# Will this change to a Trainium2 kernel pass its check?

The kernel runs 3 model parts in a row (dcn, ernie, nllbd) on the 8 cores of one Trainium2 chip. It is written with Tile and Bass and kept as a source tree under src/, which a build step joins into one file. The check builds it, runs it in the instruction-level simulator with the race detector on, and compares the outputs with a reference. The source before the change passes.

## The change

~~~diff
--- a/src/common/kit.py
+++ b/src/common/kit.py
@@ -17,7 +17,7 @@
         self.model.bank_of = self.arena.bank_of
         self.flags: set[str] = set()
         self.chain = None
-        self.left: dict[str, float] = {}
+        self.ranks: dict[str, int] = {}
         self.stream, self.pipeline = Stream(self, loads), Pipeline(self)
         self.sb, self.ring = self.arena.sb, self.arena.ring
         self.exchanges: dict[str, float] = {}
@@ -35,7 +35,7 @@
         self.log.append((stage, self.model.now))
         self.stream.pump()
     def stage(self, name: str, groups):
-        self.chain.left = self.left.get(name, self.chain.left)
+        self.chain.rank = self.ranks.get(name, self.chain.rank)
         self.enter(name)
         yield from groups
         self.flags.add(name)
--- a/src/common/weave.py
+++ b/src/common/weave.py
@@ -9,9 +9,8 @@
         except StopIteration as end:
             return end.value
 class Chain:
-    def __init__(self, name: str, groups):
-        self.name, self.groups, self.done, self.group = name, groups, False, None
-        self.left = 0.0
+    def __init__(self, name: str, groups, rank: int):
+        self.name, self.groups, self.rank, self.done, self.group = name, groups, rank, False, None
     def trace(self) -> None:
         self.group = next(self.groups, None)
         self.done = self.group is None
@@ -28,13 +27,13 @@
     for chain in chains:
         trace(chain)
     while any(not c.done for c in chains):
-        waiting = sorted(((c.start(model, kit.flags), -c.left, i) for i, c in enumerate(chains) if not c.done))
-        start, left, i = waiting[0]
+        waiting = sorted(((c.start(model, kit.flags), -c.rank, i) for i, c in enumerate(chains) if not c.done))
+        start, rank, i = waiting[0]
         chain = chains[i]
         assert start < float("inf"), [(c.name, c.group) for c in chains]
         engine, *rest = chain.group
         if engine != AFTER:
-            rivals = [w for w in waiting if w[1] < left and chains[w[2]].group[0] != AFTER]
+            rivals = [w for w in waiting if w[1] < rank and chains[w[2]].group[0] != AFTER]
             for other_start, _, j in sorted(rivals, key=lambda w: w[1]):
                 patience = min(PATIENCE, rest[0]) if chains[j].group[0] == engine else SAME
                 if other_start < start + patience:
--- a/src/plan.py
+++ b/src/plan.py
@@ -6,21 +6,21 @@
 from src.nllbd import plan as nllbd
 LONG = [
     ("dcn.in", 0, 8), ("dcn.c0", 8, 13), ("dcn.d1", 12, 22), ("dcn.d2", 21, 36), ("dcn.c1", 25, 36),
-    ("dcn.d3", 35, 40), ("dcn.c2", 39, 52), ("ernie.norm", 51, 63), ("nllbd.mem", 60, 66), ("ernie.qkv.a", 63, 75),
-    ("ernie.attn.a", 72, 79), ("ernie.o.a", 76, 82), ("ernie.x1.a", 79, 94), ("ernie.up.a", 91, 117),
-    ("ernie.down.a", 114, 123), ("ernie.out.a", 120, 134), ("nllbd.in", 131, 146), ("nllbd.qkv", 143, 156),
-    ("nllbd.attn", 153, 160), ("nllbd.o", 157, 170), ("nllbd.cq", 167, 178), ("nllbd.cattn", 175, 183),
-    ("nllbd.co", 180, 195), ("nllbd.up", 192, 201), ("nllbd.down", 198, 203), ("nllbd.out", 200, 206),
-    ("end", 205, 206),
+    ("dcn.d3", 35, 40), ("dcn.c2", 39, 52), ("ernie.norm", 51, 63), ("nllbd.mem", 60, 66), ("ernie.qkv.a", 63, 79),
+    ("ernie.attn.a", 76, 87), ("ernie.o.a", 84, 92), ("ernie.x1.a", 89, 101), ("ernie.up.a", 98, 125),
+    ("ernie.down.a", 122, 131), ("ernie.out.a", 128, 138), ("nllbd.in", 135, 155), ("nllbd.qkv", 152, 157),
+    ("nllbd.attn", 154, 160), ("nllbd.o", 157, 169), ("nllbd.cq", 166, 174), ("nllbd.cattn", 171, 179),
+    ("nllbd.co", 176, 189), ("nllbd.up", 186, 194), ("nllbd.down", 191, 199), ("nllbd.out", 196, 217),
+    ("end", 204, 217),
 ]
 HEAVY = [
-    ("ernie.attn.e", 74, 88), ("ernie.attn.b", 85, 104), ("ernie.attn.c", 101, 119), ("ernie.x1.b", 116, 132),
-    ("ernie.x1.c", 129, 165), ("ernie.out.b", 162, 189), ("ernie.out.c", 186, 208), ("end.fill", 205, 206),
+    ("ernie.attn.e", 69, 84), ("ernie.attn.b", 81, 116), ("ernie.attn.c", 113, 131), ("ernie.x1.b", 128, 140),
+    ("ernie.x1.c", 137, 183), ("ernie.out.b", 180, 207), ("ernie.out.c", 204, 207), ("end.fill", 204, 217),
 ]
 LIGHT = [
-    ("nllbd.ckv", 83, 84), ("ernie.qkv.e", 63, 77), ("ernie.qkv.b", 74, 97), ("ernie.qkv.c", 94, 104),
-    ("ernie.o.b", 101, 119), ("ernie.o.c", 116, 132), ("ernie.up.b", 129, 155), ("ernie.down.b", 152, 165),
-    ("ernie.up.c", 162, 176), ("ernie.down.c", 173, 206),
+    ("nllbd.ckv", 81, 82), ("ernie.qkv.e", 63, 72), ("ernie.qkv.b", 69, 92), ("ernie.qkv.c", 89, 116),
+    ("ernie.o.b", 113, 131), ("ernie.o.c", 128, 140), ("ernie.up.b", 137, 174), ("ernie.down.b", 171, 183),
+    ("ernie.up.c", 180, 203), ("ernie.down.c", 200, 217),
 ]
 STAGES = [Stage(*s, chain) for chain, stages in enumerate((LONG, HEAVY, LIGHT)) for s in stages]
 FIRST, LAST = "dcn.in", "end"
--- a/src/schedule.py
+++ b/src/schedule.py
@@ -21,13 +21,10 @@
     "ernie.hT.all.a": 8.5, "ernie.osum.in.a": 6.0, "ernie.h2T.all.a": 6.0, "ernie.part.in.a": 5.0,
     "nllbd.in": 5.0, "nllbd.mix.own": 4.5, "nllbd.mix.cross": 4.5, "nllbd.part.in": 4.0,
 }
-LEFT = {
-    "ernie.norm": 200, "nllbd.mem": 90, "ernie.qkv.a": 100, "ernie.attn.a": 99, "ernie.o.a": 98, "ernie.x1.a": 78, "ernie.up.a": 70,
-    "ernie.out.a": 60, "nllbd.in": 56, "nllbd.qkv": 48, "nllbd.attn": 46, "nllbd.o": 38, "nllbd.cq": 33, "nllbd.cattn": 30,
-    "nllbd.co": 22, "nllbd.up": 18, "nllbd.down": 14, "nllbd.out": 7,
-    "ernie.attn.e": 95, "ernie.attn.b": 94, "ernie.attn.c": 85, "ernie.x1.b": 75, "ernie.x1.c": 60, "ernie.out.b": 20, "ernie.out.c": 14,
-    "nllbd.ckv": 40, "ernie.qkv.e": 96, "ernie.qkv.b": 97, "ernie.qkv.c": 90, "ernie.o.b": 84, "ernie.o.c": 72, "ernie.up.b": 54,
-    "ernie.down.b": 44, "ernie.up.c": 38, "ernie.down.c": 30,
+RANKS = {
+    **{f"ernie.{name}": 8 for name in ("attn.e", "attn.b", "attn.c", "x1.b", "x1.c", "out.b", "out.c")},
+    **{f"ernie.{name}": 6 for name in ("qkv.e", "qkv.b", "qkv.c", "o.b", "o.c")},
+    **{name: 3 for name in ("nllbd.ckv", "ernie.up.b", "ernie.down.b", "ernie.up.c", "ernie.down.c")},
 }
 def run(tc, ins, outs) -> None:
     with tc.sbuf_pool(name="sbuf", bufs=1) as sbuf, tc.psum_pool(name="psum", bufs=1) as psum, tc.manual_schedule():
@@ -38,13 +35,11 @@
         with exchange.opened(kit, landings) as kit.net:
             dcn(kit)
             kit.exchanges, kit.outputs = EXCHANGES, make_outputs(kit)
-            kit.left = LEFT
-            weave(kit, [Chain("long", long_chain(kit)), Chain("heavy", heavy_chain(kit)), Chain("light", light_chain(kit))])
+            kit.ranks = RANKS
+            weave(kit, [Chain("long", long_chain(kit), 5), Chain("heavy", heavy_chain(kit), 8), Chain("light", light_chain(kit), 6)])
             kit.enter("end.fill")
-            kit.outputs["out1.c"].send()
-            kit.outputs["out1.c"].own()
+            kit.outputs["out1.c"].finish(fence=True)
             nllbd_leave.finish(kit)
-            kit.outputs["out1.c"].finish(fence=True)
         kit.enter("end")
         print("LOG", kit.model.free[PE], [(n, round(t, 1)) for n, t in kit.log])
 def make_outputs(kit) -> dict:
@@ -136,6 +131,7 @@
 def heavy_chain(kit):
     low, stage, landed = kit.ring(0, 3), kit.stage, kit.net.landed
     rings = kit.ring(0, 2), kit.ring(2, 1), kit.ring(2, 1)
+    yield AFTER, "ernie.qkv.a"
     yield AFTER, "ernie.qkv.e"
     yield from stage("ernie.attn.e", attention.attend(kit, "e", (1,), *rings))
     yield AFTER, "ernie.qkv.b"
@@ -155,6 +151,9 @@
     for name in ("out1.e", "out1.b"):
         kit.outputs[name].finish()
     yield from stage("ernie.out.c", ernie_leave.run(kit, low, C))
+    yield POOL, 0.1
+    kit.outputs["out1.c"].send()
+    kit.outputs["out1.c"].own()
 def light_chain(kit):
     ring, stage, landed = kit.ring(3, 3), kit.stage, kit.net.landed
     yield AFTER, "nllbd.mem"
~~~

## Review

The diff replaces LEFT by RANKS, moves the send and own of out1.c into heavy_chain, and adds a yield AFTER "ernie.qkv.a" there. What do the chains in src/schedule.py do around these hunks, and which stages use which ring banks and which finish calls?

~~~text
$ cat -n src/schedule.py | sed -n '28,107p'
28	    "ernie.attn.e": 95, "ernie.attn.b": 94, "ernie.attn.c": 85, "ernie.x1.b": 75, "ernie.x1.c": 60, "ernie.out.b": 20, "ernie.out.c": 14,
29	    "nllbd.ckv": 40, "ernie.qkv.e": 96, "ernie.qkv.b": 97, "ernie.qkv.c": 90, "ernie.o.b": 84, "ernie.o.c": 72, "ernie.up.b": 54,
30	    "ernie.down.b": 44, "ernie.up.c": 38, "ernie.down.c": 30,
31	}
32	def run(tc, ins, outs) -> None:
33	    with tc.sbuf_pool(name="sbuf", bufs=1) as sbuf, tc.psum_pool(name="psum", bufs=1) as psum, tc.manual_schedule():
34	        kit = Kit(tc, ins, outs, sbuf, psum, plan.STAGES, plan.slots(), plan.loads())
35	        kit.vec = Vectors(kit, plan.GROUPS)
36	        landings = {name: kit.sb(name)[:] for name in plan.LANDINGS}
37	        landings |= {name: outputs.landing(kit, name, *sizes) for name, sizes in OUTPUTS.items()}
38	        with exchange.opened(kit, landings) as kit.net:
39	            dcn(kit)
40	            kit.exchanges, kit.outputs = EXCHANGES, make_outputs(kit)
41	            kit.left = LEFT
42	            weave(kit, [Chain("long", long_chain(kit)), Chain("heavy", heavy_chain(kit)), Chain("light", light_chain(kit))])
43	            kit.enter("end.fill")
44	            kit.outputs["out1.c"].send()
45	            kit.outputs["out1.c"].own()
46	            nllbd_leave.finish(kit)
47	            kit.outputs["out1.c"].finish(fence=True)
48	        kit.enter("end")
49	        print("LOG", kit.model.free[PE], [(n, round(t, 1)) for n, t in kit.log])
50	def make_outputs(kit) -> dict:
51	    y0, ya, yb, yc = (kit.sb(name) for name in ("dcn.y", "ernie.y.a", "ernie.y.b", "ernie.y.c"))
52	    half, out = SHARE // 2, lambda name, *args, **more: outputs.Output(kit, name, *args, **more)
53	    every = [
54	        out("out0", y0[:], 0, 0, blocks=4, pieces=4),
55	        out("out1.a", ya[:], 1, 0, part=(1, 2)),
56	        out("out1.e", yb[:half, :], 1, 0, part=(0, 2)),
57	        out("out1.b", yb[half:, :], 1, 1),
58	        out("out1.c", yc[:], 1, 2),
59	    ]
60	    return {o.name: o for o in every}
61	def dcn(kit) -> None:
62	    consts.make(kit)
63	    dcn_enter.load(kit)
64	    kit.enter("dcn.in")
65	    warm(kit, 38)
66	    turns = kit.ring(2, 4)
67	    dcn_enter.turned(kit, turns, 0)
68	    kit.enter("dcn.c0")
69	    tiles = cross.start(kit, kit.ring(0, 2))
70	    dcn_enter.turned(kit, turns, 1)
71	    dcn_enter.own_channels(kit)
72	    kit.vec.turn("dcn.cols", kit.ring(6, 1))
73	    cross.run(kit, 0, tiles)
74	    kit.enter("dcn.d1")
75	    deep.first(kit, kit.ring(2, 4))
76	    kit.enter("dcn.d2")
77	    sums = deep.start_second(kit, kit.ring(2, 2))
78	    kit.enter("dcn.c1")
79	    cross.run(kit, 1, pairs.banks(kit.ring(0, 2), 4))
80	    deep.second(kit, sums)
81	    kit.enter("dcn.d3")
82	    sums = deep.last(kit, kit.ring(4, 4))
83	    kit.enter("dcn.c2")
84	    tail.cross(kit, kit.ring(0, 4))
85	    tail.norm(kit)
86	    rope.double(kit)
87	    warm(kit, 22)
88	    kit.vec.turn("ernie.cols", kit.ring(3, 1))
89	    kit.model.reset()
90	    tail.finish(kit, sums)
91	def long_chain(kit):
92	    high, stage, landed = kit.ring(6, 2), kit.stage, kit.net.landed
93	    y0, y1a = kit.outputs["out0"], kit.outputs["out1.a"]
94	    kit.hooks = {
95	        "ernie.osum.in.a": [lambda: ernie_enter.gather(kit, 2)],
96	        "ernie.h2T.all.a": [lambda: y0.send(1)],
97	        "nllbd.in": [lambda: y0.send(1)],
98	        "nllbd.mix.own": [lambda: y0.send(2), lambda: y1a.send(1)],
99	    }
100	    yield from stage("ernie.norm", ernie_enter.run(kit, kit.ring(0, 4)))
101	    yield from rope.tables(kit, kit.ring(2, 2))
102	    yield PE, 0.2
103	    kit.vec.turn("nllbd.turned", kit.ring(7, 1))
104	    yield from stage("nllbd.mem", memory.turned(kit, kit.ring(0, 2)))
105	    yield from stage("ernie.qkv.a", qkv.run(kit, high, QUERIES["a"]))
106	    yield from stage("ernie.attn.a", attention.attend(kit, "a", (0,), high, high, high))
107	    yield from stage("ernie.o.a", oproj.run(kit, high, A))
~~~

The lines printed end inside long_chain; heavy_chain, which two hunks alter, and light_chain follow in src/schedule.py. What order of stages, AFTER flags and rings do the three chains set before the change?

~~~text
$ cat -n src/schedule.py | sed -n '108,185p'
108	    yield from stage("ernie.x1.a", oproj.norm(kit, high, A))
109	    yield PE, 0.2
110	    kit.vec.turn("nllbd.norms", high)
111	    yield from stage("ernie.up.a", mlp.up(kit, high, A))
112	    yield from stage("ernie.down.a", mlp.down(kit, high, A))
113	    y0.own()
114	    yield from stage("ernie.out.a", ernie_leave.run(kit, high, A))
115	    yield from stage("nllbd.in", nllbd_enter.send(kit))
116	    yield from nllbd_enter.begin(kit)
117	    yield from narrow.norm(kit, high, kit.sb("nllbd.in"), "a", parts=2)
118	    yield from stage("nllbd.qkv", narrow.qkv(kit, high))
119	    yield from stage("nllbd.attn", attend.own(kit, high))
120	    banks = yield from residual.begin(kit, high, "o")
121	    yield from stage("nllbd.o", residual.run(kit, banks, "o", kit.sb("nllbd.in")))
122	    yield from stage("nllbd.cq", narrow.norm(kit, high, kit.sb("nllbd.x"), "c"))
123	    yield from narrow.cross_q(kit, high)
124	    yield AFTER, "nllbd.ckv"
125	    yield from stage("nllbd.cattn", attend.cross(kit, high))
126	    banks = yield from residual.begin(kit, high, "co")
127	    yield from stage("nllbd.co", residual.run(kit, banks, "co", kit.sb("nllbd.x")))
128	    yield from stage("nllbd.up", narrow.norm(kit, high, kit.sb("nllbd.x"), "m"))
129	    yield from nllbd_mlp.up(kit, high)
130	    yield from stage("nllbd.down", nllbd_mlp.down(kit, high))
131	    y0.finish()
132	    y1a.own()
133	    y1a.finish()
134	    ps = yield from nllbd_leave.begin(kit, high)
135	    yield from stage("nllbd.out", nllbd_leave.run(kit, ps))
136	def heavy_chain(kit):
137	    low, stage, landed = kit.ring(0, 3), kit.stage, kit.net.landed
138	    rings = kit.ring(0, 2), kit.ring(2, 1), kit.ring(2, 1)
139	    yield AFTER, "ernie.qkv.e"
140	    yield from stage("ernie.attn.e", attention.attend(kit, "e", (1,), *rings))
141	    yield AFTER, "ernie.qkv.b"
142	    yield from stage("ernie.attn.b", attention.attend(kit, "b", (2, 3), *rings))
143	    yield AFTER, "ernie.qkv.c"
144	    yield from stage("ernie.attn.c", attention.attend(kit, "c", (4, 5), *rings))
145	    for c in (B, C):
146	        yield from landed(f"ernie.osum.in.{c.name}")
147	        yield from stage(f"ernie.x1.{c.name}", oproj.norm(kit, low, c))
148	    yield from landed("ernie.part.in.b")
149	    yield from stage("ernie.out.b", ernie_leave.run(kit, low, B))
150	    for name in ("out1.e", "out1.b"):
151	        yield POOL, 0.1
152	        kit.outputs[name].send()
153	        kit.outputs[name].own()
154	    yield from landed("ernie.part.in.c")
155	    for name in ("out1.e", "out1.b"):
156	        kit.outputs[name].finish()
157	    yield from stage("ernie.out.c", ernie_leave.run(kit, low, C))
158	def light_chain(kit):
159	    ring, stage, landed = kit.ring(3, 3), kit.stage, kit.net.landed
160	    yield AFTER, "nllbd.mem"
161	    yield from stage("ernie.qkv.e", qkv.run(kit, ring, QUERIES["e"]))
162	    for name in "bc":
163	        yield from landed(f"ernie.hT.all.{name}")
164	        yield from stage(f"ernie.qkv.{name}", qkv.run(kit, ring, QUERIES[name]))
165	        if name == "b":
166	            yield from stage("nllbd.ckv", memory.products(kit, ring))
167	    for c in (B, C):
168	        yield AFTER, f"ernie.attn.{c.name}"
169	        yield from stage(f"ernie.o.{c.name}", oproj.run(kit, ring, c))
170	    for c in (B, C):
171	        yield from landed(f"ernie.h2T.all.{c.name}")
172	        yield from stage(f"ernie.up.{c.name}", mlp.up(kit, ring, c))
173	        yield from stage(f"ernie.down.{c.name}", mlp.down(kit, ring, c))
~~~

The chains in src/schedule.py show heavy on banks 0 to 2, light on ring(3, 3) and long on ring(6, 2) from ernie.qkv.a on, after other rings in its first stages; these lines show the order of stages and not the placement of tiles. The diff alters the stage tables of src/plan.py, which run hands to Kit as plan.STAGES; which files and definitions use slots, stages, the plan's starts and ends, and the flags?

~~~text
$ grep -rnE 'STAGES|Stage\(|def slots|def loads|bank_of|\.left\b|LEFT|\.flags|release|\.chain\b|class |\.enter\(|\.begins|\.ends' src
src/ernie/config.py:13:class Chunk:
src/ernie/config.py:29:class Queries:
src/ernie/plan.py:54:def slots() -> list[Slot]:
src/ernie/plan.py:80:def loads():
src/nllbd/plan.py:12:def slots() -> list[Slot]:
src/nllbd/plan.py:48:def loads():
src/schedule.py:24:LEFT = {
src/schedule.py:34:        kit = Kit(tc, ins, outs, sbuf, psum, plan.STAGES, plan.slots(), plan.loads())
src/schedule.py:41:            kit.left = LEFT
src/schedule.py:43:            kit.enter("end.fill")
src/schedule.py:48:        kit.enter("end")
src/schedule.py:64:    kit.enter("dcn.in")
src/schedule.py:68:    kit.enter("dcn.c0")
src/schedule.py:74:    kit.enter("dcn.d1")
src/schedule.py:76:    kit.enter("dcn.d2")
src/schedule.py:78:    kit.enter("dcn.c1")
src/schedule.py:81:    kit.enter("dcn.d3")
src/schedule.py:83:    kit.enter("dcn.c2")
src/dcn/plan.py:18:def slots() -> list[Slot]:
src/dcn/plan.py:62:def loads() -> dict[str, list[Load]]:
src/common/model.py:16:class Emptied:
src/common/model.py:21:class Model:
src/common/model.py:23:        self.bank_of: dict[str, int] = {}
src/common/model.py:38:        if name in self.bank_of:
src/common/model.py:39:            base = self.bank_of[name] * BANK
src/common/model.py:99:class Engine:
src/common/model.py:121:class Timed:
src/common/kit.py:8:class Kit:
src/common/kit.py:17:        self.model.bank_of = self.arena.bank_of
src/common/kit.py:18:        self.flags: set[str] = set()
src/common/kit.py:19:        self.chain = None
src/common/kit.py:20:        self.left: dict[str, float] = {}
src/common/kit.py:38:        self.chain.left = self.left.get(name, self.chain.left)
src/common/kit.py:39:        self.enter(name)
src/common/kit.py:41:        self.flags.add(name)
src/common/outputs.py:6:class Output:
src/common/arena.py:6:class Stage:
src/common/arena.py:12:class Slot:
src/common/arena.py:38:        if dies.chain == born.chain:
src/common/arena.py:56:class Ring:
(63 lines in all)
~~~

The chain lines left open how the tracer picks among chains. The second file of the diff is src/common/weave.py: what does weave do with the sort key and with AFTER?

~~~text
$ cat -n src/common/weave.py | sed -n '1,60p'
1	from src.common.model import is_ap
2	AFTER = "after"
3	PATIENCE = 0.3
4	SAME = 0.12
5	def straight(groups):
6	    while True:
7	        try:
8	            next(groups)
9	        except StopIteration as end:
10	            return end.value
11	class Chain:
12	    def __init__(self, name: str, groups):
13	        self.name, self.groups, self.done, self.group = name, groups, False, None
14	        self.left = 0.0
15	    def trace(self) -> None:
16	        self.group = next(self.groups, None)
17	        self.done = self.group is None
18	    def start(self, model, flags: set) -> float:
19	        engine, *rest = self.group
20	        if engine == AFTER:
21	            return 0.0 if rest[0] in flags else float("inf")
22	        return max([model.free[engine]] + [model.when_written(x) if is_ap(x) else x.when_free(model) for x in rest[1:]])
23	def weave(kit, chains: list[Chain]) -> None:
24	    model = kit.model
25	    def trace(chain: Chain) -> None:
26	        kit.chain = chain
27	        chain.trace()
28	    for chain in chains:
29	        trace(chain)
30	    while any(not c.done for c in chains):
31	        waiting = sorted(((c.start(model, kit.flags), -c.left, i) for i, c in enumerate(chains) if not c.done))
32	        start, left, i = waiting[0]
33	        chain = chains[i]
34	        assert start < float("inf"), [(c.name, c.group) for c in chains]
35	        engine, *rest = chain.group
36	        if engine != AFTER:
37	            rivals = [w for w in waiting if w[1] < left and chains[w[2]].group[0] != AFTER]
38	            for other_start, _, j in sorted(rivals, key=lambda w: w[1]):
39	                patience = min(PATIENCE, rest[0]) if chains[j].group[0] == engine else SAME
40	                if other_start < start + patience:
41	                    start, chain = other_start, chains[j]
42	                    break
43	            model.now = start
44	        trace(chain)
~~~

The lines of src/schedule.py did not show how the planned numbers in the diff become memory. src/plan.py carries the altered stages: what do their two numbers become there?

~~~text
$ cat -n src/plan.py | sed -n '1,80p'
1	from dataclasses import replace
2	from src.common import consts
3	from src.common.arena import Stage
4	from src.dcn import plan as dcn
5	from src.ernie import plan as ernie
6	from src.nllbd import plan as nllbd
7	LONG = [
8	    ("dcn.in", 0, 8), ("dcn.c0", 8, 13), ("dcn.d1", 12, 22), ("dcn.d2", 21, 36), ("dcn.c1", 25, 36),
9	    ("dcn.d3", 35, 40), ("dcn.c2", 39, 52), ("ernie.norm", 51, 63), ("nllbd.mem", 60, 66), ("ernie.qkv.a", 63, 75),
10	    ("ernie.attn.a", 72, 79), ("ernie.o.a", 76, 82), ("ernie.x1.a", 79, 94), ("ernie.up.a", 91, 117),
11	    ("ernie.down.a", 114, 123), ("ernie.out.a", 120, 134), ("nllbd.in", 131, 146), ("nllbd.qkv", 143, 156),
12	    ("nllbd.attn", 153, 160), ("nllbd.o", 157, 170), ("nllbd.cq", 167, 178), ("nllbd.cattn", 175, 183),
13	    ("nllbd.co", 180, 195), ("nllbd.up", 192, 201), ("nllbd.down", 198, 203), ("nllbd.out", 200, 206),
14	    ("end", 205, 206),
15	]
16	HEAVY = [
17	    ("ernie.attn.e", 74, 88), ("ernie.attn.b", 85, 104), ("ernie.attn.c", 101, 119), ("ernie.x1.b", 116, 132),
18	    ("ernie.x1.c", 129, 165), ("ernie.out.b", 162, 189), ("ernie.out.c", 186, 208), ("end.fill", 205, 206),
19	]
20	LIGHT = [
21	    ("nllbd.ckv", 83, 84), ("ernie.qkv.e", 63, 77), ("ernie.qkv.b", 74, 97), ("ernie.qkv.c", 94, 104),
22	    ("ernie.o.b", 101, 119), ("ernie.o.c", 116, 132), ("ernie.up.b", 129, 155), ("ernie.down.b", 152, 165),
23	    ("ernie.up.c", 162, 176), ("ernie.down.c", 173, 206),
24	]
25	STAGES = [Stage(*s, chain) for chain, stages in enumerate((LONG, HEAVY, LIGHT)) for s in stages]
26	FIRST, LAST = "dcn.in", "end"
27	GROUPS = [*dcn.GROUPS, *ernie.GROUPS, *nllbd.GROUPS]
28	LANDING = "dcn.in"
29	LANDINGS = [s.name for s in (*dcn.landings(LANDING), *ernie.landings(LANDING), *nllbd.landings(LANDING))]
30	def slots():
31	    shared = [*consts.slots(FIRST, LAST, "ernie.qkv.c", "ernie.norm"), *(slot for group in GROUPS for slot in group.slots())]
32	    return shared + dcn.slots() + dcn.landings(LANDING) + ernie.slots() + ernie.landings(LANDING) + nllbd.slots() + nllbd.landings(LANDING)
33	def loads():
34	    d, e, n = dcn.loads(), ernie.loads(), nllbd.loads()
35	    held = lambda event, *groups: [replace(load, after=event) for group in groups for load in group]
36	    return [
37	        *d["c0"], *d["cols"],
38	        *held("dcn.x", d["d1"][:1]), *d["d1"][1:], *d["d2"][:1], *d["c1"], *d["d2"][1:], *d["d3"], *d["rows"][:1], *d["c2"], *d["rows"][1:],
39	        *e["cols"], *e["rope"], *n["vectors"][:1], *n["vectors"][2:], *e["heads"], *n["memory"],
40	        *held("ernie.hT.all.a", e["out"], n["vectors"][1:2], e["up"], e["down"]),
41	        *held("ernie.osum.in.a", n["narrow"][:2]),
42	        *held("ernie.h2T.all.a", n["narrow"][2:], n["own"]),
43	        *held("nllbd.in", n["cross"]),
44	        *held("nllbd.mix.own", n["mlp"]),
45	    ]
~~~

src/plan.py shows that the numbers become Stage objects with a chain; weave shows that AFTER waits for a flag at tracing time. How does src/common/arena.py place slots of different chains whose planned times overlap or not, and who orders a reuse?

~~~text
$ cat -n src/common/arena.py | sed -n '1,80p'
1	from dataclasses import dataclass
2	from src.common.dims import BANK, BANKS, P, size_of
3	ALIGN = 32
4	MARGINS = ((16.0, 20.0), (12.0, 15.0), (8.0, 15.0), (5.0, 12.0), (1.0, 10.0))
5	@dataclass(frozen=True)
6	class Stage:
7	    name: str
8	    start: float
9	    end: float
10	    chain: int = 0
11	@dataclass(frozen=True)
12	class Slot:
13	    name: str
14	    shape: tuple
15	    dtype: object
16	    born: str
17	    dies: str
18	    copies: int = 1
19	    @property
20	    def stride(self) -> int:
21	        n = size_of(self.dtype)
22	        for d in self.shape[1:]:
23	            n *= d
24	        return -(-n // ALIGN) * ALIGN
25	    @property
26	    def nbytes(self) -> int:
27	        return self.stride * self.copies
28	def place(slots: list[Slot], stages: list[Stage], margins=MARGINS[-1]) -> tuple[dict[str, int], int]:
29	    near, far = margins
30	    at = {s.name: (i, s) for i, s in enumerate(stages)}
31	    life = {}
32	    for s in slots:
33	        (a, born), (b, dies) = at[s.born], at[s.dies]
34	        assert s.name not in life and born.start <= dies.end, s.name
35	        life[s.name] = (a, born, b, dies)
36	    def before(x, y) -> bool:
37	        (_, _, end, dies), (start, born, _, _) = x, y
38	        if dies.chain == born.chain:
39	            return end < start and dies.end + near <= born.start
40	        return dies.end + far <= born.start
41	    def apart(x, y) -> bool:
42	        return before(x, y) or before(y, x)
43	    done: list[tuple[int, int, tuple]] = []
44	    offsets = {}
45	    for slot in sorted(slots, key=lambda s: (-s.nbytes, life[s.name][0], life[s.name][2])):
46	        mine = life[slot.name]
47	        busy = sorted((lo, hi) for lo, hi, other in done if not apart(mine, other))
48	        start = 0
49	        for lo, hi in busy:
50	            if start + slot.nbytes <= lo:
51	                break
52	            start = max(start, hi)
53	        offsets[slot.name] = start
54	        done.append((start, start + slot.nbytes, mine))
55	    return offsets, max(hi for _, hi, _ in done)
56	class Ring:
57	    def __init__(self, arena: "Arena", first: int, count: int, more: tuple = ()):
58	        assert first + count <= BANKS
59	        self.arena, self.banks, self.count, self.turn = arena, [*range(first, first + count), *more], count + len(more), 0
60	    def next(self, shape, dtype, name: str = "ps"):
61	        nbytes = size_of(dtype)
62	        for d in shape[1:]:
63	            nbytes *= d
64	        wide = -(-nbytes // BANK)
65	        if self.turn % self.count + wide > self.count:
66	            self.turn = 0
67	        bank = self.banks[self.turn % self.count]
68	        self.turn = (self.turn + wide) % self.count
69	        return self.arena.bank(bank, shape, dtype, name)
70	class Arena:
71	    def __init__(self, sbuf, psum, slots: list[Slot], stages: list[Stage], limit: int):
72	        self.sbuf, self.psum = sbuf, psum
73	        self.slots = {s.name: s for s in slots}
74	        for margins in MARGINS:
75	            self.offsets, self.total = place(slots, stages, margins)
76	            if self.total <= limit:
77	                break
78	        assert self.total <= limit, f"the plan takes {self.total} bytes of a partition, {limit} are there"
79	        self.tiles: dict[tuple[str, int], object] = {}
80	        self.bank_of: dict[str, int] = {}
~~~

src/plan.py gives ernie.slots() from another file, and the grep put it at line 54 of src/ernie/plan.py. Which born and dying stages do the tiles of attention, qkv, out1 and up carry there?

~~~text
$ cat -n src/ernie/plan.py | sed -n '1,80p'
1	from src.common.arena import Slot
2	from src.common.dims import BF16, CORES, D, F32, HALF, KD, P, SHARE
3	from src.common.stream import blocks
4	from src.common.vectors import Group
5	from src.ernie import rope
6	from src.ernie.config import A, BLOCKS, C, CHUNKS, HEADS, HIDDEN, MINE, PARTS, QUERIES, TOKENS
7	GROUPS = [Group("ernie.cols", {"ernie_g_a": D, "ernie_g_m": D}, "dcn.in", "dcn.c2", "ernie.x1.c")]
8	KH = HIDDEN // P
9	WIDE = SHARE * CORES
10	def query_slots(q) -> list[Slot]:
11	    at = lambda name: f"ernie.{name}.{q.name}"
12	    n = WIDE if q.keys else CORES * q.share
13	    return [
14	        Slot(at("raw"), (P, n), BF16, at("qkv"), at("qkv"), copies=3),
15	        Slot(at("rope"), (P, n), BF16, at("qkv"), at("qkv"), copies=4),
16	        *([Slot(at("vT"), (P, n), BF16, at("qkv"), at("qkv"))] if q.keys else []),
17	    ]
18	def attention_slots(name: str, keys: int) -> list[Slot]:
19	    at = lambda part: f"ernie.{part}.{name}"
20	    return [
21	        Slot(at("p"), (P, 1, keys * P), BF16, at("attn"), at("attn"), copies=3),
22	        Slot(at("pT"), (P, keys, HEADS, P), BF16, at("attn"), at("attn"), copies=2),
23	        Slot(at("sm"), (P, 3, 1), F32, at("attn"), at("attn"), copies=4),
24	    ]
25	def chunk_slots(c) -> list[Slot]:
26	    at = lambda name: f"ernie.{name}.{c.name}"
27	    first_mix = {"a": "ernie.attn.a", "b": "ernie.attn.e", "c": "ernie.attn.c"}[c.name]
28	    return [
29	        Slot(at("mix"), (P, HEADS, CORES, c.share), BF16, first_mix, at("o")),
30	        Slot(at("osum"), (P, CORES, KD, c.share), BF16, at("o"), at("x1")),
31	        Slot(at("x1T"), (P, KD, c.share), F32, at("x1"), at("out")),
32	        Slot(at("x1g"), (P, KD, c.share), F32, at("x1"), at("x1")),
33	        Slot(at("sq"), (P, KD, c.share), BF16, at("x1"), at("x1")),
34	        Slot(at("ms"), (c.share, 1), F32, at("x1"), at("x1")),
35	        Slot(at("diag"), (c.share, c.share), F32, at("x1"), at("x1")),
36	        Slot(at("h2T"), (P, KD, c.share), BF16, at("x1"), at("up")),
37	        Slot(at("th"), (P, c.tokens), F32, at("up"), at("up"), copies=2),
38	        Slot(at("act"), (P, c.tokens), F32, at("up"), at("up"), copies=2),
39	        Slot(at("hidT"), (P, KH, c.tokens), BF16, at("up"), at("down")),
40	        Slot(at("part"), (P, CORES, KD, c.share), BF16, at("down"), at("out")),
41	        Slot(at("yT"), (P, KD, c.share), BF16, at("out"), at("out")),
42	        Slot(at("y"), (c.share, D), BF16, at("out"), "end" if c is A else "end.fill"),
43	    ]
44	def landings(born: str) -> list[Slot]:
45	    out = [Slot(f"ernie.hT.all.{name}", (P, CORES, KD, SHARE), BF16, born, f"ernie.qkv.{last}") for name, last in zip("abc", "ebc")]
46	    for c in CHUNKS:
47	        at = lambda name: f"ernie.{name}.{c.name}"
48	        out += [
49	            Slot(at("osum.in"), (P, CORES, KD, c.share), BF16, born, at("x1")),
50	            Slot(at("h2T.all"), (P, CORES, KD, c.share), BF16, born, at("up")),
51	            Slot(at("part.in"), (P, CORES, KD, c.share), BF16, born, at("out")),
52	        ]
53	    return out
54	def slots() -> list[Slot]:
55	    qkv, attn = "ernie.qkv.c", "ernie.attn.c"
56	    out = [slot for q in QUERIES.values() for slot in query_slots(q)] + [slot for c in CHUNKS for slot in chunk_slots(c)]
57	    out += [slot for name, keys in (("a", 2), ("e", 2), ("b", 4), ("c", BLOCKS)) for slot in attention_slots(name, keys)]
58	    return out + [
59	        *(Slot(f"ernie.hT.{name}", (P, KD, SHARE), BF16, "ernie.norm", "ernie.attn.a") for name in "abc"[:PARTS]),
60	        Slot("ernie.wq", (P, KD, HEADS * P), BF16, "dcn.in", qkv),
61	        Slot("ernie.wk", (P, KD, P), BF16, "dcn.in", qkv),
62	        Slot("ernie.wv", (P, KD, P), BF16, "dcn.in", qkv),
63	        Slot("ernie.wo", (P, HEADS, D), BF16, "dcn.c2", f"ernie.o.{C.name}"),
64	        Slot("ernie.wg", (P, KD, HIDDEN), BF16, "ernie.norm", f"ernie.up.{C.name}"),
65	        Slot("ernie.wu", (P, KD, HIDDEN), BF16, "ernie.norm", f"ernie.up.{C.name}"),
66	        Slot("ernie.wd", (P, KH, D), BF16, "dcn.c2", f"ernie.down.{C.name}"),
67	        Slot("ernie.cs", (P, 2, BLOCKS, 64), BF16, "dcn.in", "ernie.norm"),
68	        Slot("ernie.cs2", (P, 2, BLOCKS, 64, 2), BF16, "dcn.c2", "ernie.norm"),
69	        Slot("ernie.cosT", (P, TOKENS), BF16, "ernie.norm", qkv),
70	        Slot("ernie.sinT", (P, TOKENS), BF16, "ernie.norm", qkv),
71	        Slot("ernie.y0T", (P, KD, MINE), BF16, "ernie.norm", f"ernie.x1.{C.name}"),
72	        Slot("ernie.y0g", (P, KD, MINE), F32, "ernie.norm", "ernie.norm"),
73	        Slot("ernie.junk", (P, HALF), BF16, "dcn.c2", "dcn.c2", copies=2),
74	        Slot("ernie.ss", (P, 2), F32, "dcn.c2", "ernie.norm"),
75	        Slot("ernie.diag", (P, MINE), F32, "ernie.norm", "ernie.norm"),
76	        Slot("ernie.qT", (P, HEADS, TOKENS), BF16, "ernie.qkv.a", attn),
77	        Slot("ernie.kT", (P, TOKENS), BF16, "ernie.qkv.a", attn),
78	        Slot("ernie.v", (P, BLOCKS, P), BF16, "ernie.qkv.a", attn),
79	    ]
80	def loads():
~~~

The diff moves kit.outputs["out1.c"].send and own ahead of the end of weave, and the grep placed the class Output at line 6 of src/common/outputs.py. What waits and queues do send, own and finish use?

~~~text
$ cat -n src/common/outputs.py | sed -n '1,75p'
1	from concourse import mybir
2	from src.common.dims import BF16, CORES, D, SHARE, WIDE_BLOCK
3	SP = mybir.EngineType.SP
4	def landing(kit, name: str, blocks: int, rows: int):
5	    return kit.nc.dram_tensor(name.replace(".", "_"), [blocks, CORES, rows, D], BF16)[:, :, :, :]
6	class Output:
7	    def __init__(self, kit, name: str, rows, index: int, first: int, blocks: int = 1, part: tuple = (0, 1), pieces: int = 1):
8	        self.kit, self.name, self.rows, self.blocks, self.pieces, self.sent = kit, name, rows, blocks, pieces, 0
9	        start, step = part
10	        self.count = SHARE // step
11	        whole = kit.outs[index][first * WIDE_BLOCK : (first + blocks) * WIDE_BLOCK, :]
12	        self.out = whole.rearrange("(s r q e) d -> s r q e d", s=blocks, r=CORES, e=step)[:, :, :, start, :]
13	    def send(self, count: int = 99) -> None:
14	        land, n = self.kit.net.landings[self.name], self.count // self.pieces
15	        for i in range(self.sent, min(self.sent + count, self.pieces)):
16	            q = slice(i * n, (i + 1) * n)
17	            rows = self.rows[q.start * self.blocks : q.stop * self.blocks, :]
18	            self.kit.net.to_first(self.name, lambda rank: land[:, rank, q, :].rearrange("s q d -> q s d"), rows)
19	            self.sent = i + 1
20	    def own(self) -> None:
21	        self.kit.nc.sync.dma_start(out=self.out[:, 0].rearrange("s q d -> q s d"), in_=self.rows)
22	    def finish(self, fence: bool = False) -> None:
23	        kit, land = self.kit, self.kit.net.landings[self.name]
24	        self.send()
25	        kit.net.end_first(self.name, self.pieces)
26	        if fence:
27	            kit.nc.gpsimd.memset(kit.sb("fence")[:], 0.0)
28	        for arm in kit.tc.SwitchCoreId([SP]):
29	            if arm.logical % CORES == 0:
30	                for s in range(self.blocks):
31	                    kit.nc.sync.dma_start(out=self.out[s, 1:], in_=land[s, 1:])
~~~

place in src/common/arena.py lets slots share bytes across chains when their planned times lie at least the far margin apart. The diff adds AFTER "ernie.qkv.a" in heavy_chain; long_chain runs qkv.run for "a" and light_chain for "e". Which writes of ernie.qT, kT and v and which waits for landings does src/ernie/qkv.py hold?

~~~text
$ cat -n src/ernie/qkv.py | sed -n '1,60p'
1	from src.common.dims import ACT, BF16, CORES, F32, KD, P, SHARE
2	from src.common.mm import busy, in_units, turn
3	from src.common.model import DVE, PE, SCALAR, Emptied
4	from src.ernie import rope
5	from src.ernie.config import HEADS, SCALE
6	def run(kit, ring, q):
7	    nc, wq, v, every = kit.nc, kit.sb("ernie.wq"), kit.sb("ernie.v"), kit.sb(f"ernie.hT.all.{'abc'[q.part]}")
8	    qT, kT, wide = kit.sb("ernie.qT"), kit.sb("ernie.kT"), SHARE * CORES
9	    all_cols = slice(q.part * wide, (q.part + 1) * wide)
10	    def of_keys(k: int):
11	        tokens = every[:, :, k, :]
12	        return tokens.rearrange("p r (e u) -> p e r u", e=2) if q.part == 0 else tokens
13	    def project(weight, rhs, n: int):
14	        ps = ring.next((P, n), F32)
15	        yield from in_units(nc, ps, ps[:], [(weight[:, k, :], rhs(k)) for k in range(KD)], n)
16	        return ps
17	    of_queries = lambda k: every[:, :, k, q.start : q.start + q.share]
18	    heads = [(wq[:, :, m * P : (m + 1) * P], of_queries, q.cols, qT[:, m, q.cols], SCALE) for m in range(HEADS)]
19	    keys = [(kit.sb("ernie.wk")[:], of_keys, all_cols, kT[:, all_cols], 1.0)]
20	    finish = None
21	    for i, (weight, rhs, cols, out, scale) in enumerate(keys * q.keys + heads):
22	        n = cols.stop - cols.start
23	        ps = yield from project(weight, rhs, n)
24	        raw = kit.sb(f"ernie.raw.{q.name}", i)[:, :n]
25	        yield SCALAR, 0.35, ps[:]
26	        nc.scalar.activation(out=raw, in_=ps[:], func=ACT.Copy, scale=scale)
27	        if finish:
28	            yield from finish
29	        yield DVE, 0.4, raw
30	        finish = rope.turn_pairs(kit, ring, raw, out, cols, q.name, 2 * i)
31	    if q.keys:
32	        vT = kit.sb(f"ernie.vT.{q.name}")
33	        ps = yield from project(kit.sb("ernie.wv")[:], of_keys, wide)
34	        yield SCALAR, 0.38, ps[:]
35	        nc.scalar.copy(out=vT[:], in_=ps[:])
36	    yield from finish
37	    if q.keys:
38	        back = ring.next((P, 2, P), BF16)
39	        yield PE, busy(2, P), Emptied(back), vT[:]
40	        for j in range(2):
41	            turn(kit, back[:, j, :], vT[:, j * P : (j + 1) * P], P)
42	        yield DVE, 0.3, back[:]
43	        nc.vector.tensor_copy(out=v[:, 2 * q.part : 2 * q.part + 2, :], in_=back[:])
~~~

src/ernie/plan.py shows ernie.mix.b born at ernie.attn.e and shared until ernie.o.b. heavy_chain runs attention.attend for "e", "b" and "c". Which blocks does attend read, and what does it await in src/ernie/attention.py?

~~~text
$ cat -n src/ernie/attention.py | sed -n '1,60p'
1	from src.common.dims import BF16, F32, HALF, P, spans
2	from src.common.mm import busy, turn
3	from src.common.model import DVE, PE, SCALAR, Emptied
4	from src.common.softmax import divide, peak, powers
5	from src.ernie.config import HEADS, home, keys_of
6	ONE = slice(0, 1)
7	def scores(kit, ps, head: int, block: int) -> None:
8	    nc, width, masks, kT = kit.nc, keys_of(block) * P, kit.sb("masks"), kit.sb("ernie.kT")
9	    q = kit.sb("ernie.qT")[:, head, block * P : (block + 1) * P]
10	    mask = (masks[:, 0::2, :], masks[:, 1:3, :])[block] if block < 2 else masks[:, 0, :]
11	    masked = slice(width - (2 * P if block < 2 else P), width)
12	    nc.tensor.matmul(ps[:, masked], lhsT=kit.sb("ident")[:], rhs=mask, start=True, stop=False)
13	    nc.tensor.matmul(ps[:, masked], lhsT=q, rhs=kT[:, masked], start=False, stop=True)
14	    for a, n in spans(masked.start, HALF):
15	        nc.tensor.matmul(ps[:, a : a + n], lhsT=q, rhs=kT[:, a : a + n], start=True, stop=True)
16	def attend(kit, name: str, blocks, for_scores, for_turns, for_mix):
17	    nc, v = kit.nc, kit.sb("ernie.v")
18	    tile = lambda part, i: kit.sb(f"ernie.{part}.{name}", i)
19	    def begin(i: int, block: int, head: int):
20	        width = keys_of(block) * P
21	        ps = for_scores.next((P, 1, width), F32)
22	        yield PE, busy(1, width + P), Emptied(ps), kit.sb("ernie.qT")[:, head, block * P : (block + 1) * P], kit.sb("ernie.kT")[:, :width]
23	        scores(kit, ps[:, 0, :], head, block)
24	        probs, stats = tile("p", i)[:, :, :width], tile("sm", i)
25	        yield DVE, 0.07 + width / 960, ps[:]
26	        peak(kit, ps, stats, ONE)
27	        yield SCALAR, 0.3 + width / 1200, stats[:, 0, :]
28	        powers(kit, ps, probs, stats, 0)
29	        return i, block, head, probs
30	    def turned(i: int, block: int, head: int, probs):
31	        yield DVE, 0.5, tile("sm", i)[:, 1, :]
32	        divide(kit, probs, tile("sm", i), ONE)
33	        n = keys_of(block)
34	        back = for_turns.next((P, n, P), BF16)
35	        yield PE, busy(n, P), Emptied(back), probs
36	        for k in range(n):
37	            turn(kit, back[:, k, :], probs[:, 0, k * P : (k + 1) * P], P)
38	        on_dve = head == 1 and block < 2
39	        yield (DVE if on_dve else SCALAR), 0.1 + n * P / 1200, back[:]
40	        copy = nc.vector.tensor_copy if on_dve else nc.scalar.copy
41	        copy(out=tile("pT", block)[:, :n, head, :], in_=back[:])
42	    def mixed(block: int):
43	        pT, n = tile("pT", block), keys_of(block)
44	        chunk, cores, cols = home(block)
45	        ps = for_mix.next((P, HEADS, P), F32)
46	        yield PE, busy(n, 2 * P), Emptied(ps), pT[:, :n, :, :], v[:, :n, :]
47	        for k in range(n):
48	            nc.tensor.matmul(ps[:], lhsT=v[:, k, :], rhs=pT[:, k, :, :], start=k == 0, stop=k == n - 1)
49	        yield DVE, 0.42, ps[:]
50	        out = kit.sb(f"ernie.mix.{chunk.name}")[:, :, cores, cols]
51	        nc.vector.tensor_copy(out=out, in_=ps[:].rearrange("p h (s q) -> p h s q", s=cores.stop - cores.start))
52	    before, to_mix = None, None
53	    units = [(block, head) for block in blocks for head in range(HEADS)]
54	    for i, unit in enumerate([*units, None]):
55	        this = (yield from begin(i, *unit)) if unit else None
56	        if before:
57	            yield from turned(*before)
58	        if to_mix is not None:
59	            yield from mixed(to_mix)
60	        to_mix = before[1] if before and before[2] == HEADS - 1 else None
~~~

The lines of place give offsets and make no tiles, so who orders a reuse of shared bytes is still open. Arena.offsets is filled at line 75 of src/common/arena.py: how does the arena hand out tiles?

~~~text
$ cat -n src/common/arena.py | sed -n '79,125p'
79	        self.tiles: dict[tuple[str, int], object] = {}
80	        self.bank_of: dict[str, int] = {}
81	    def sb(self, name: str, copy: int = 0):
82	        slot = self.slots[name]
83	        copy %= slot.copies
84	        if (name, copy) not in self.tiles:
85	            offset = self.offsets[name] + copy * slot.stride
86	            tile = self.sbuf.tile(list(slot.shape), slot.dtype, offset=offset, name=f"{name.replace('.', '_')}_{copy}")
87	            self.tiles[name, copy] = tile
88	        return self.tiles[name, copy]
89	    def bank(self, bank: int, shape, dtype, name: str):
90	        assert shape[0] <= P
91	        tile = self.psum.tile(list(shape), dtype, offset=bank * BANK, name=name)
92	        self.bank_of[tile[:].tensor.name] = bank
93	        return tile
94	    def ring(self, first: int, count: int, more: tuple = ()) -> Ring:
95	        return Ring(self, first, count, more)
~~~

Arena.sb places tiles at fixed offsets; src/ernie/attention.py holds no landing wait. Open hazards: out1.c send order, the moved fence, landing waits, and SBUF sharing when the trace departs from the plan. Output calls kit.net, made by exchange.opened, likely in the file src/common/exchange.py. How do landed, to_first and end_first order increments and waits?

~~~text
$ cat -n src/common/exchange.py | sed -n '1,80p'
1	from contextlib import contextmanager
2	from concourse import mybir
3	from concourse.libnrt import get_dma_mask_from_physical
4	from concourse.replica_groups import PhysicalAddress, logical_to_physical_core_id
5	from src.common.dims import CORES, GROUPS
6	from src.common.model import POOL
7	from src.common.weave import AFTER
8	ARM = mybir.EngineType.Pool
9	FIXED, RATE = 4.0, 0.11e6
10	ALL_ENGINES = 16
11	def address(arm, rank: int):
12	    logical = arm.logical - arm.logical % CORES + rank
13	    return PhysicalAddress.from_phys(logical_to_physical_core_id(logical, arm.node_id_4), node_id=arm.node_id_4)
14	def target(arm, rank: int) -> dict:
15	    pa = address(arm, rank)
16	    return {"pid": pa.pnc, "routing_id": pa.rid, "dma_engine_mask": get_dma_mask_from_physical(arm.pa.phys, pa.phys)}
17	def incoming(arm, rank: int) -> int:
18	    return get_dma_mask_from_physical(address(arm, rank).phys, arm.pa.phys).bit_count()
19	class Exchange:
20	    def __init__(self, kit, cc, landings: dict):
21	        self.kit, self.cc, self.landings = kit, cc, landings
22	        self.sem = dict(zip(landings, cc.sems, strict=True))
23	        self.rings_free = 0.0
24	    def _touch(self, name: str):
25	        some = self.landings[name]
26	        while len(some.shape) > 2:
27	            some = some[:, 0]
28	        return self.kit.nc.gpsimd.tensor_copy(out=self.kit.sb("fence")[:1, :1], in_=some[:1, :1])
29	    def _broadcast(self, name: str, src, **form) -> None:
30	        model, out, sem = self.kit.model, self.landings[name], self.sem[name]
31	        inc = self.cc.remote_dma_broadcast_einops(out, src, remote_sem=sem, **form)
32	        self.cc.wait_inc(sem, inc, acquire=[out])
33	        start = max(model.free[POOL], model.when_written(src))
34	        model.free[POOL] = start + 0.05
35	        nbytes = out.nbytes() / RATE
36	        if name in self.kit.exchanges:
37	            arrival = start + self.kit.exchanges[name] + 0.5 * max(0.0, self.rings_free - start)
38	        else:
39	            arrival = max(start, self.rings_free) + nbytes + FIXED
40	        self.rings_free = max(start, self.rings_free) + nbytes
41	        model.arrives(out, arrival)
42	        self.kit.flags.add(f"{name}.sent")
43	        if name in self.kit.exchanges:
44	            self.kit.event(name, self._touch(name))
45	            for send in self.kit.hooks.get(name, []):
46	                send()
47	    def gather(self, name: str, src, pattern: str, sizes=None) -> None:
48	        self._broadcast(name, src, repeat=pattern, sizes=sizes)
49	    def scatter(self, name: str, src, pattern: str, sizes=None) -> None:
50	        self._broadcast(name, src, rearrange=pattern, sizes=sizes)
51	    def landed(self, name: str):
52	        if f"{name}.sent" not in self.kit.flags:
53	            yield AFTER, f"{name}.sent"
54	    def swap_pairs(self, name: str, pieces: list) -> None:
55	        out, sem = self.landings[name], self.sem[name]
56	        for arm in self.kit.tc.SwitchCoreId([ARM]):
57	            for piece, src in pieces:
58	                self.cc.remote_dma(piece(out), src, remote_sem=sem, **target(arm, arm.logical % CORES ^ 1))
59	        self.cc.wait_inc(sem, ALL_ENGINES * len(pieces), acquire=[out])
60	    def to_first(self, name: str, piece, src) -> None:
61	        sem = self.sem[name]
62	        for arm in self.kit.tc.SwitchCoreId([ARM]):
63	            rank = arm.logical % CORES
64	            if rank:
65	                self.cc.remote_dma(piece(rank), src, remote_sem=sem, **target(arm, 0))
66	        self.rings_free = max(self.kit.model.now, self.rings_free) + (CORES - 1) * src.nbytes() / RATE
67	    def end_first(self, name: str, pieces: int) -> None:
68	        out, sem = self.landings[name], self.sem[name]
69	        for arm in self.kit.tc.SwitchCoreId([ARM]):
70	            if arm.logical % CORES == 0:
71	                self.cc.wait_inc(sem, pieces * sum(incoming(arm, r) for r in range(1, CORES)), acquire=[out])
72	@contextmanager
73	def opened(kit, landings: dict):
74	    with kit.tc.collective(replica_groups=GROUPS, shared_outs=list(landings.values()), sems=len(landings)) as cc:
75	        yield Exchange(kit, cc, landings)
~~~

src/common/exchange.py shows one semaphore per landing (line 22), broadcasts followed by their wait_inc, and landed gating only the tracing. Those lines do not show the guards of nllbd_leave.finish or the library's treatment of overlapping tiles; these stay open. Does the changed kernel pass when ranks, plan and out1.c order change together?

## Verdict

1. The change replaces LEFT by ranks, refits the plan, adds AFTER "ernie.qkv.a" in heavy_chain and sends out1.c inside that chain. 2. attend for block 1 reads kT and v (attention.py 13, 48). Their slots are born at ernie.qkv.a (ernie/plan.py 77-78), so that stage likely writes the part-0 keys. Rank 6 of light now lets qkv.e precede qkv.a, whereas LEFT gave 100 against 96. The new AFTER blocks attn.e until the qkv.a flag is set (weave.py 21), and attn.b and attn.c keep their own AFTER. 3. No cycle shows: light waits for nllbd.mem, attn.b, attn.c and landings, heavy for qkv.a, qkv.e, qkv.b, qkv.c and landings, and long waits for nllbd.ckv of light. 4. PSUM: heavy has banks 0-2, light 3-5, long 6-7 from ernie.qkv.a on, after banks 0-3 and 7 in its first stages (schedule.py 92, 100-105, 137-138, 159). 5. out1.c: y.c dies at end.fill, later than its send; the landing has its own semaphore (exchange.py 22), and finish calls its wait_inc on core 0 (outputs.py 25, exchange.py 70-71). The fence now precedes nllbd_leave.finish, whose code was not read: open, likely harmless. 6. SBUF: the plan starts attn.e at 69 although qkv.a ends at 79, so attn.e likely runs later than planned. An early birth is conservative. Its tiles may meet ernie.up.a, planned at 98 against an end of 84; the far margin of at least 10 likely absorbs this. The library's handling of overlapping tiles was not read: open. This risk weighs most and likely comes out harmless.

Forecast: passes.

## The check

~~~text
tile_stack_dcn_ernie_nllbd.py: 43 modules, 1936 lines
Relative error of output 0 in the simulator: 3.301e-03
Relative error of output 1 in the simulator: 4.540e-03
Relative error of output 2 in the simulator: 5.549e-03
1 passed
~~~

## What the pass rests on

The check passed the changed kernel, with output errors from 3.301e-03 to 5.549e-03. The most telling guard is likely AFTER "ernie.qkv.a" in heavy_chain, while the keys flag of QUERIES was never read. Which of the queries a, e, b and c in src/ernie/config.py carry keys?

~~~text
$ grep -rnE 'Queries|QUERIES|keys|part|start|share' src/ernie/config.py
15:    start: int
16:    share: int
19:        return slice(self.start, self.start + self.share)
22:        return slice(CORES * self.start, CORES * (self.start + self.share))
25:        return CORES * self.share
29:class Queries:
31:    part: int
32:    start: int
33:    share: int
34:    keys: bool
37:        first = CORES * (SHARE * self.part + self.start)
38:        return slice(first, first + CORES * self.share)
39:QUERIES = {q.name: q for q in (Queries("a", 0, 0, 16, True), Queries("e", 0, 16, 16, False), Queries("b", 1, 0, 32, True), Queries("c", 2, 0, 32, True))}
40:def keys_of(block: int) -> int:
~~~

The weave of src/common/weave.py asks Model.when_written for the operands of a group, and attention.py line 22 names kT there. The class Model stands at line 21 of src/common/model.py. Does a tensor that no traced instruction has written hold the group back, or does it count as ready?

~~~text
$ cat -n src/common/model.py | sed -n '14,80p'
14	        n *= size
15	    return n
16	class Emptied:
17	    def __init__(self, tile):
18	        self.tile = tile[:]
19	    def when_free(self, model) -> float:
20	        return model.when_read(self.tile)
21	class Model:
22	    def __init__(self):
23	        self.bank_of: dict[str, int] = {}
24	        self.reset()
25	    def reset(self) -> None:
26	        self.free = dict.fromkeys(ENGINES, 0.0)
27	        self.written: dict[str, list] = {}
28	        self.read: dict[str, list] = {}
29	        self.matmuls = [(-WINDOW, 0.0, 2 * BAR)]
30	        self.now = 0.0
31	    def _where(self, ap) -> tuple[str, int, int]:
32	        name, size, (pitch, _), *dims = ap.tensor.name, size_of(ap.dtype), *ap.ap
33	        if isinstance(ap.offset, int):
34	            lo = ap.offset % pitch if pitch else ap.offset
35	            hi = lo + sum(step * (count - 1) for step, count in dims) + 1
36	        else:
37	            lo, hi = 0, pitch
38	        if name in self.bank_of:
39	            base = self.bank_of[name] * BANK
40	            return "psum", base + lo * size, base + hi * size
41	        return name, lo * size, hi * size
42	    @staticmethod
43	    def _last(table: dict, place, engine: str = "") -> float:
44	        key, lo, hi = place
45	        times = [t + (SYNC if who != engine else 0.0) for a, b, t, who in table.get(key, ()) if a < hi and lo < b]
46	        return max(times, default=0.0)
47	    def when_written(self, ap) -> float:
48	        return self._last(self.written, self._where(ap))
49	    def when_read(self, ap) -> float:
50	        return self._last(self.read, self._where(ap))
51	    def put(self, table: dict, place, time: float, engine: str) -> None:
52	        key, lo, hi = place
53	        rest = [x for x in table.get(key, ()) if not (lo <= x[0] and x[1] <= hi and x[2] <= time)]
54	        table[key] = [*rest, (lo, hi, time, engine)]
55	    def arrives(self, ap, time: float) -> None:
56	        self.put(self.written, self._where(ap), time, "")
57	    def run(self, engine: str, took: float, outs: list, ins: list, columns_: tuple = ()) -> None:
58	        ins, outs = [self._where(x) for x in ins], [self._where(x) for x in outs]
59	        start = self.free[engine]
60	        for place in ins:
61	            start = max(start, self._last(self.written, place, engine))
62	        for place in outs:
63	            start = max(start, self._last(self.written, place, engine), self._last(self.read, place, engine))
64	        if engine == PE:
65	            took = self._matmul(start, took, *columns_)
66	        end = self.free[engine] = start + took
67	        for place in ins:
68	            self.put(self.read, place, end, engine)
69	        for place in outs:
70	            self.put(self.written, place, end, engine)
71	    def work(self, until: float) -> float:
72	        since = until - WINDOW
73	        return sum(n * (min(end, until) - max(start, since)) / (end - start) for start, end, n in self.matmuls if end > since)
74	    def _matmul(self, start: float, passes: float, n: int, rows: int) -> float:
75	        self.matmuls = [m for m in self.matmuls if m[1] > start - WINDOW]
76	        took = passes * max(LEAST, n * (FAST if self.work(start) >= BAR else SLOW))
77	        self.matmuls.append((start, start + took, n * rows / 128))
78	        return took
79	def took(engine: str, name: str, kwargs: dict, out) -> float:
80	    source = next((kwargs[k] for k in ("in_", "in0") if is_ap(kwargs.get(k))), out)
~~~

config.py line 39 gives keys True for a and False for e, and model.py line 46 gives an unwritten operand the time 0.0, so the model holds nothing back. Only qkv.run writes ernie.v in the lines read, at its end. Does heavy_chain without AFTER "ernie.qkv.a" trace the mix of attn.e too early?

AFTER "ernie.qkv.a" keeps heavy_chain from tracing attention for block 1 before qkv.a has written the keys and, as its last instruction, blocks 0 and 1 of ernie.v. The flag of qkv.e does not cover the keys, as e has none. Model.when_written gives 0.0 for unwritten bytes, and attn.e of heavy and qkv.e of light now outrank long with 8 and 6 against 5. Without the line, the matmul of mixed or of scores should precede the write in the trace, with no dependency to hold it, and read unwritten bytes of ernie.v or ernie.kT.

~~~diff
--- a/src/schedule.py
+++ b/src/schedule.py
@@ -131,7 +131,6 @@
 def heavy_chain(kit):
     low, stage, landed = kit.ring(0, 3), kit.stage, kit.net.landed
     rings = kit.ring(0, 2), kit.ring(2, 1), kit.ring(2, 1)
-    yield AFTER, "ernie.qkv.a"
     yield AFTER, "ernie.qkv.e"
     yield from stage("ernie.attn.e", attention.attend(kit, "e", (1,), *rings))
     yield AFTER, "ernie.qkv.b"
~~~

The kernel should build, and the simulator should stop with a bad read, likely a read of ernie_kT_0.

~~~text
tile_stack_dcn_ernie_nllbd.py: 43 modules, 1935 lines
E   concourse.bass_interp.WorkerFailure: Worker process crashed during simulation: 1 (exit code 1), 2 (exit code 1), 3 (exit code 1), 4 (exit code 1), 5 (exit code 1), 6 (exit code 1), 7 (exit code 1), 8 (exit code 1)
E   Worker 1 raised RuntimeError: Attempt to read data for sbuf tensor ernie_kT_0_4054 (id: 103) accessed memory that's potentially conflicting with
E     - dcn_cols_0_367 (debug: Some(OpDebugInfo(OpDebugInfoData { op_name: None, tensorizer_id: None, filename: Some("tile_stack_dcn_ernie_nllbd.py"), lineno: Some(111), bass_funcname: Some("common_arena__Arena.sb"), kernel_name: Some("test_tile_stack_dcn_ernie_nllbd:timed_kernel"), 
E    [len(self.mem_ids) = 233]
E   caused by RuntimeError: in instruction I-4106: OpDebugInfo(OpDebugInfoData { op_name: None, tensorizer_id: None, filename: Some("tile_stack_dcn_ernie_nllbd.py"), lineno: Some(228), bass_funcname: Some("common_model__Engine.__getattr__.<locals>.timed"), kernel_name: Some("test_tile_stack_dcn_ernie_nllbd:timed_kernel"), 
E   (The other workers' errors are in this exception's `raised`, and on stderr.)
1 failed
~~~

## Why

In src/schedule.py, heavy_chain now yields AFTER "ernie.qkv.a" before attn.e, so weave does not trace that attention before qkv.a has set its flag. Query a has keys=True, and its stage writes the part of ernie.kT and ernie.v that block 1 reads; qkv.e has keys=False, so its flag does not cover them. Model.when_written gives 0.0 for unwritten bytes and does not hold the group back. The run without the line bears this out: a read of ernie_kT_0 met memory potentially conflicting with dcn_cols_0. The runs do not isolate the fence move, the out1.c send or the new slot times.

With the new ranks and plan, the kernel passed with the qkv.a flag awaited and failed without it, while the earlier source passed without that line under its LEFT values and its own plan.

Read before the verdict: src/schedule.py:28-107, src/schedule.py:108-185, src/common/weave.py:1-60, src/plan.py:1-80, src/common/arena.py:1-80, src/ernie/plan.py:1-80, src/common/outputs.py:1-75, src/ernie/qkv.py:1-60, src/ernie/attention.py:1-60, src/common/arena.py:79-125, src/common/exchange.py:1-80.
